# Will this change to a Trainium2 kernel pass its check?

The kernel runs 3 model parts in a row (internlm, longf, tinymoe) on the 8 cores of one Trainium2 chip. It is written with Tile and Bass and kept as a source tree under src/, which a build step joins into one file. The check builds it, runs it in the instruction-level simulator with the race detector on, and compares the outputs with a reference. The source before the change passes.

## The change

~~~diff
--- a/src/common/program.py
+++ b/src/common/program.py
@@ -11,12 +11,11 @@
         self.marks = Marks(tc)
         self.stream = Stream(tc, self.marks)
         self.flips = Banks(self.arena, [0, 1])
-        self.spread = Banks(self.arena, [2, 3, 4, 5])
         self.pairs = Banks(self.arena, [2, 3])
         self.wide = Banks(self.arena, [2, 3, 4, 5], width=2)
         self.turns = Banks(self.arena, [5, 4])
         self.mixes = Banks(self.arena, [5])
-        self.heads = Banks(self.arena, [6, 7])
+        self.heads = Banks(self.arena, [7, 6])
         self.parts = Banks(self.arena, [4, 5])
         self.far = Banks(self.arena, [6, 7])
         self.near = Banks(self.arena, [2, 3])
--- a/src/internlm/attention.py
+++ b/src/internlm/attention.py
@@ -5,7 +5,7 @@
 from src.internlm.config import HEAD, QUERIES, SCALE, TILES
 BANK_TILES = 4
 def score(k, plan, i, g):
-    ring = k.pairs if i < BANK_TILES else k.wide
+    ring = (k.pairs if i else k.parts) if i < BANK_TILES else k.wide
     out = ring.take("score", [P, i + 1, P], F32)
     query, keys = plan.qkT[:, i, g, :], plan.qkT[:, :, QUERIES, :]
     for first in range(0, i + 1, BANK_TILES):
@@ -13,21 +13,23 @@
         k.nc.tensor.matmul(out[:, first:last, :], lhsT=query, rhs=keys[:, first:last, :], start=True, stop=last <= i)
     chain(k.nc, out[:, i, :], [(k.consts.ident[:], k.consts.upto[:])], start=False)
     return out
+def score_heads(k, plan, i):
+    plan.scores[i] = [score(k, plan, i, g)[:].rearrange("t j r -> t (j r)") for g in range(QUERIES)]
 def begin_weights(k, plan, i):
-    scores = [score(k, plan, i, g)[:].rearrange("t j r -> t (j r)") for g in range(QUERIES)]
     tiles = plan.weighted[i] = [plan.weights.take() for _ in range(QUERIES)]
     flat = [t[:].rearrange("t j r -> t (j r)")[:, : (i + 1) * P] for t in tiles]
     plan.scored[i] = flat, plan.small.take()[:]
-    exponents(k.nc, flat, scores, SCALE, plan.scored[i][1])
+    exponents(k.nc, flat, plan.scores[i], SCALE, plan.scored[i][1])
 def end_weights(k, plan, i):
     normalize(k.nc, *plan.scored[i])
 def weigh(k, plan, i):
+    score_heads(k, plan, i)
     begin_weights(k, plan, i)
     end_weights(k, plan, i)
-def flip_weights(k, plan, i):
+def flip_weights(k, plan, i, engines=("dve", "act")):
     count = i + 1
     turned = plan.weightsT.take()
-    for g, engine in enumerate(("dve", "act")):
+    for g, engine in enumerate(engines):
         bank = k.turns.take("turn", [P, count, P], BF16)
         flip(k.nc, bank, [plan.weighted[i][g][:, j, :] for j in range(count)], k.consts.ident)
         copy(k.nc, engine, turned[:, :count, g, :], bank[:])
--- a/src/internlm/loads.py
+++ b/src/internlm/loads.py
@@ -13,7 +13,7 @@
         yield Load(tile, tile[:], k.ins[f"internlm_{name}"][rows, :].rearrange("(i p) e -> p i e", p=P))
 def first_loads(k, plan):
     x = [Load(plan.x[i], plan.x[i][:], k.ins["internlm_x"][i * P : (i + 1) * P, :]) for i in range(TILES)]
-    yield Load(plan.gain_row, plan.gain_row[:], k.ins["internlm_g_a"][:].unsqueeze(0), "scalar")
+    yield Load(plan.gain_raw, plan.gain_raw[:], k.ins["internlm_g_a"][:].rearrange("(p s) -> p s", s=STEPS), "scalar")
     yield x[0]
     yield from projection_loads(k, plan, 0, (1, 2))
     yield x[1]
--- a/src/internlm/output.py
+++ b/src/internlm/output.py
@@ -11,9 +11,9 @@
     bank = banks.take("share", [P, columns.stop - columns.start], F32)
     chain(k.nc, bank[:], [(plan.mixed[i][:, g, :], plan.w_o[:, g, columns]) for g in range(QUERIES)])
     return bank[:]
-def near_part(k, link, plan, i):
+def near_part(k, link, plan, i, engines=("act", "dve")):
     part = plan.near_part.take()
-    for columns, engine in zip(HALVES, ("act", "dve")):
+    for columns, engine in zip(HALVES, engines):
         copy(k.nc, engine, part[:, columns], share(k, k.parts, plan, i, columns))
     rows.scatter(link, plan.near_parts[i][:], part[:])
 def near_sum(k, link, plan, i):
@@ -33,7 +33,7 @@
     part = part[:] if i == 0 else part[:, :, FAR]
     for width, first, count, mine in ((FAR_COLUMNS, READ, BANK_OWNERS, FAR), (NEAR_COLUMNS, 0, CORES // 2, FIRST))[: 2 if i == 0 else 1]:
         for owners, columns in by_owners(first, width, count):
-            bank = share(k, k.parts, plan, i, columns)
+            bank = share(k, k.parts if i == 1 else k.far, plan, i, columns)
             copy(k.nc, engines[n % len(engines)], part[:, owners, mine], bank.rearrange("t (s c) -> t s c", c=width))
             n += 1
     link.scatter(plan.far_parts[i][:], part, "R t S c -> S t R c")
--- a/src/internlm/plan.py
+++ b/src/internlm/plan.py
@@ -1,4 +1,4 @@
-from src.common.arena import A, B, C, D, Ring
+from src.common.arena import A, C, D, Ring
 from src.common.memory import GATHERED, WORK, WORK_END, X_OWN, Y_ALL
 from src.common.types import BF16, CORES, F32, P
 from src.internlm.config import (
@@ -41,16 +41,15 @@
         self.y_far = s.take("y_far", [P, PACK], BF16, "crit2-moe")
         self.far = k.nc.dram_tensor("far", [CORES, P, PACK], BF16)
         self.first_xT = a.sbuf("first_xT", [P, STEPS, P], BF16, A + 8192, "attn1-attn2")
-        self.near_part = Ring(a, "near_part", [P, READ], BF16, B + 33_792, 2, "attn1-attn2")
-        self.far_part = Ring(a, "far_part", [P, CORES, BOTH], BF16, B + 25_600, 2, "proj1-attn2")
+        self.near_part = s.ring("near_part", [P, READ], BF16, 2, "attn1-attn2")
+        self.far_part = Ring(a, "far_part", [P, CORES, BOTH], BF16, A + 28_672, 2, "proj1-attn2")
         self.junk = Ring(a, "junk", [P, WIDTH], BF16, A + 24_576, 1, "load-attn1")
-        self.xg = Ring(a, "xg", [P, WIDTH], BF16, A + 28_672, 2, "load-attn1")
-        self.gain = a.sbuf("gain", [P, WIDTH], BF16, B + 25_600, "load-attn1")
-        self.gain_row = a.sbuf("gain_row", [1, WIDTH], BF16, B + 29_696, "load")
         s = k.area(WORK, WORK_END)
         self.angles = [
             [s.take(name, [P, len(part), HEAD // 2], BF16, "load-attn1") for name in ("cos", "sin")] for part in ANGLE_PARTS
         ]
+        self.gain_raw = s.take("gain_raw", [P, STEPS], BF16, "load")
+        self.gain = s.take("gain", [P, STEPS], F32, "load-attn1")
         self.root = s.take("root", [P, TILES], F32, "load-attn1")
         self.mean_square = s.take("mean_square", [P, TILES], F32, "load-attn1")
         self.raw = s.ring("raw", [P, TURNED, HEAD], BF16, 1, "attn1")
@@ -62,8 +61,8 @@
         self.weightsT = s.ring("weightsT", [P, TILES, QUERIES, P], BF16, 1, "attn1")
         self.small = s.ring("small", [P, 4, QUERIES], F32, 4, "attn1")
         self.mix = k.area(X_OWN, Y_ALL).ring("mix", [P, QUERIES, P], BF16, TILES, "attn1-attn2")
-        self.scaled, self.flipped, self.projected, self.raws, self.heads = {}, {}, {}, {}, {}
-        self.scored, self.weighted, self.mixed = {}, {}, {}
+        self.flipped, self.projected, self.raws, self.heads = {}, {}, {}, {}
+        self.scores, self.scored, self.weighted, self.mixed = {}, {}, {}, {}
     def angles_of(self, i):
         part = next(n for n, tiles in enumerate(ANGLE_PARTS) if i in tiles)
         return [t[:, i - ANGLE_PARTS[part][0], :] for t in self.angles[part]]
--- a/src/internlm/tokens.py
+++ b/src/internlm/tokens.py
@@ -2,18 +2,18 @@
 from src.common.evac import copy
 from src.common.norms import inverse_root, mean_square
 from src.common.pe import flip
-from src.common.types import ALU, BF16, F32, P
-from src.internlm.config import EPS, FAR_COLUMNS, NEAR_COLUMNS, READ, STEPS, WIDTH, spot
+from src.common.types import BF16, P
+from src.internlm.config import CHUNKS, EPS, FAR_COLUMNS, NEAR_COLUMNS, READ, STEPS, WIDTH, spot
 HALF = STEPS // 2
-def spread_gain(k, plan):
-    size = WIDTH // 4
-    for n in range(4):
-        columns, bank = slice(n * size, (n + 1) * size), k.spread.take("gain", [P, size], F32)
-        k.nc.tensor.matmul(bank[:], lhsT=k.consts.row(0, 1, P), rhs=plan.gain_row[:, columns], start=True, stop=True)
-        copy(k.nc, ("dve", "act")[n % 2], plan.gain[:, columns], bank[:])
-def scale_tokens(k, plan, i):
-    plan.scaled[i] = plan.xg.take()
-    k.nc.vector.tensor_tensor(plan.scaled[i][:], plan.x[i][:], plan.gain[:], ALU.mult)
+def widen_gain(k, plan):
+    k.nc.vector.tensor_copy(plan.gain[:], plan.gain_raw[:])
+def scale_weights(k, plan, chunk, weights):
+    size = STEPS // CHUNKS
+    for n in range(size):
+        gain = plan.gain[:, chunk * size + n : chunk * size + n + 1]
+        for w in weights:
+            rows = plan.w[chunk][w][:, n, :]
+            k.nc.vector.tensor_scalar_mul(rows, rows, gain)
 def statistics(k, plan, i, core):
     one = slice(i, i + 1)
     mean_square(k.nc, plan.mean_square[:, one], plan.x[i][:], WIDTH, plan.junk.take()[:])
@@ -24,7 +24,7 @@
         k.nc.gpsimd.tensor_copy(mine[:, FAR_COLUMNS:], plan.x[i][:, bass.ds(core * NEAR_COLUMNS, NEAR_COLUMNS)])
 def flip_tokens(k, plan, i):
     xT = plan.flipped[i] = plan.xT.take() if i else plan.first_xT
-    blocks = plan.scaled[i][:].rearrange("t (p s) -> t s p", s=STEPS)
+    blocks = plan.x[i][:].rearrange("t (p s) -> t s p", s=STEPS)
     for half, engine in enumerate(("dve", "act")):
         bank = k.flips.take("flip", [P, HALF, P], BF16)
         flip(k.nc, bank, [blocks[:, half * HALF + s, :] for s in range(HALF)], k.consts.ident)
--- a/src/longf/near.py
+++ b/src/longf/near.py
@@ -34,11 +34,12 @@
     row_stats(k.nc, scratch[:, 12:14], halves, scratch[:, 0:12])
     standardize(k.nc, [out[:, half] for half in HALVES], halves, scratch[:, 12:14], EPS, scratch[:, 14:17], k.consts.half[:count, :])
 def norm_mid(k, plan):
-    norm_rows(k, plan, plan.near_wide[:], plan.near_out)
+    plan.near_mid = plan.near_wide.take()
+    norm_rows(k, plan, plan.near_mid[:], plan.near_out)
 def flip_mid(k, plan):
     for h, engine in enumerate(("act", "dve")):
         bank = k.flips.take("flip", [P, STEPS // 2, NEAR], BF16)
-        flip(k.nc, bank, cut(plan.near_wide[:, HALVES[h]]), k.consts.ident)
+        flip(k.nc, bank, cut(plan.near_mid[:, HALVES[h]]), k.consts.ident)
         for n in range(STEPS // 2):
             s = h * STEPS // 2 + n
             gain, bias = norm_of(plan, "a", s)
@@ -59,10 +60,11 @@
         chain(k.nc, out[h][:, n * P : (n + 1) * P], [(plan.near_midT[:, s, :], k.consts.eighth[:])], start=False, stop=False)
 def lower(k, link, plan):
     pairs = [(plan.near_hidden[:, f, :], plan.w_down[:, f, :]) for f in range(HIDDEN_STEPS)]
+    part = plan.near_wide.take()
     for h, engine in enumerate(("act", "dve")):
         wide_chain(k, plan.near_down, pairs, False, True, [h])
-        copy(k.nc, engine, plan.near_part[:, HALVES[h]], plan.near_down[h][:])
-    rows.scatter(link, plan.near_parts[:], plan.near_part[:])
+        copy(k.nc, engine, part[:, HALVES[h]], plan.near_down[h][:])
+    rows.scatter(link, plan.near_parts[:], part[:])
 def sum_parts(k, link, plan):
     out = half_tiles(k, "near_sum", NEAR_OWN)
     wide_chain(k, out, [(plan.near_owners[:], plan.near_parts[:])], True, True)
--- a/src/longf/plan.py
+++ b/src/longf/plan.py
@@ -27,19 +27,19 @@
         s = k.area(WORK, WORK_END - 1760)
         self.mix = s.take("mix2", [P, TOKENS], BF16, "attn2-ffn2")
         self.mix_all = s.take("mix2_all", [P, CORES, OWN], BF16, "attn2-ffn2")
-        self.near_wide = s.take("near_wide", [NEAR, WIDTH], BF16, "crit2")
         self.scored, self.weighted, self.flipped = {}, {}, {}
     def _near(self, k):
         a = k.arena
         s = k.area(LATE, LATE + 4096)
         self.xT = s.ring("x2T", [P, STEPS, P], BF16, 2, "attn2-crit2")
+        self.last_xT = a.sbuf("last_x2T", [P, STEPS, P], BF16, WORK_END - 3296, "crit2")
         self.near_mix = s.take("near_mix", [P, NEAR], BF16, "attn2-crit2")
         self.near_owners = s.take("near_owners", [NEAR, NEAR_OWN], BF16, "attn2-crit2")
         self.picks = [s.take("pick", [P, NEAR], BF16, "attn2-crit2") for _ in range(2)]
         s = k.area(LATE + 4096, LATE + 8192)
         self.near_hidden = s.take("near_hidden", [P, HIDDEN_STEPS, NEAR], BF16, "crit2")
         self.near_midT = s.take("near_midT", [P, STEPS, NEAR], BF16, "crit2")
-        self.near_part = s.take("near_part", [NEAR, WIDTH], BF16, "crit2")
+        self.near_wide = s.ring("near_wide", [NEAR, WIDTH], BF16, 1, "crit2")
         s = k.area(D + 3520, D + 8192)
         self.near_mix_all = s.take("near_mix_all", [P, CORES, NEAR], BF16, "load-crit2")
         self.near_parts = s.take("near_parts", [NEAR, WIDTH], BF16, "load-crit2")
@@ -60,8 +60,9 @@
         self.y = s.take("y2", [P, HALF], BF16, "ffn2-out")
         s = k.area(WEIGHTS2 + 4608, WEIGHTS2 + 13_824)
         self.part = [s.take("part2", [P, CORES, STEPS // 2, OWN], BF16, "moe") for _ in range(2)]
-        s = k.area(GATHERED + 12_288, GATHERED + 20_480)
+        s = k.area(GATHERED, GATHERED + 6144)
         self.midT_all = s.take("mid2T_all", [P, CORES, STEPS, OWN], BF16, "ffn2")
+        s = k.area(D + 34_816, D + 36_864)
         self.x_own = s.take("x2_own", [P, HALF], BF16, "ffn2")
         self.eighth = s.take("b_down_eighth", [P, STEPS], F32, "ffn2")
         s = k.area(D + 28_672, D + 36_864)
--- a/src/longf/tokens.py
+++ b/src/longf/tokens.py
@@ -5,7 +5,7 @@
 def rows_of(before, j):
     return before.y_near[FIRST_TILE + j][:]
 def flip_tokens(k, plan, before, j):
-    plan.flipped[j] = plan.xT.take()
+    plan.flipped[j] = plan.xT.take() if j < TILES - 1 else plan.last_xT
     bank = k.flips.take("flip", [P, STEPS, P], BF16)
     flip(k.nc, bank, cut(rows_of(before, j)), k.consts.ident)
     copy(k.nc, "act" if j == TILES - 1 else "dve", plan.flipped[j][:], bank[:])
--- a/src/schedule.py
+++ b/src/schedule.py
@@ -60,8 +60,8 @@
             "load_w_o": lambda: self.load(loads1.output_loads(k, p, self.core)),
             "stats": lambda i: tokens1.statistics(k, p, i, self.pool_core),
             "flip": lambda i: tokens1.flip_tokens(k, p, i),
-            "spread_gain": lambda: tokens1.spread_gain(k, p),
-            "scale": lambda i: tokens1.scale_tokens(k, p, i),
+            "widen_gains": lambda: tokens1.widen_gain(k, p),
+            "scale": lambda c, *weights: tokens1.scale_weights(k, p, c, weights),
             "kv": kv,
             "q": q,
             "raise_heads": lambda i: qkv1.scale_heads(k, p, i),
@@ -76,9 +76,10 @@
             "weigh": lambda i: attention1.weigh(k, p, i),
             "begin_weights": lambda i: attention1.begin_weights(k, p, i),
             "end_weights": lambda i: attention1.end_weights(k, p, i),
-            "flip_weights": lambda i: attention1.flip_weights(k, p, i),
+            "flip_weights": lambda i, *engines: attention1.flip_weights(k, p, i, engines or ("dve", "act")),
+            "score": lambda i: attention1.score_heads(k, p, i),
             "mix": lambda i: attention1.mix_values(k, p, i),
-            "near_part": lambda i: output1.near_part(k, self.link, p, i),
+            "near_part": lambda i, *engines: output1.near_part(k, self.link, p, i, engines or ("act", "dve")),
             "near_sum": lambda i: output1.near_sum(k, self.link, p, i),
             "far_part": lambda i, *engines: output1.far_part(k, self.link, p, i, engines or ("act", "dve")),
             "far_sum": lambda i: output1.far_sum(k, p, i),
@@ -88,9 +89,10 @@
         }
     def longf(self):
         k, p = self.k, self.two
+        def own_links():
+            self.connect([t[:] for t in (p.mix_all, p.midT_all, *p.parts)], 4, "own")
         def last_links():
-            arrivals = (p.mix_all, p.midT_all, *p.parts, self.three.parts, self.three.y_all)
-            self.connect([*(t[:] for t in arrivals), self.one.far[:, :, :]], 8, "last")
+            self.connect([p.midT_all[:], self.three.parts[:], self.three.y_all[:], self.one.far[:, :, :]], 4, "last")
         group = attention2.near_group()
         tile = attention2.tile_group
         near_steps = (
@@ -132,7 +134,7 @@
             "flip2": lambda j: tokens2.flip_tokens(k, p, self.one, j),
             "project2": lambda j: qkv2.project(k, p, j),
             "flip_heads2": lambda j: qkv2.flip_heads(k, p, j),
-            "links": last_links,
+            "links": lambda n: (own_links, last_links)[n](),
             "load_heads": lambda: self.load(loads2.head_loads(k, p, self.pool_core)),
             "load_biases": lambda: self.load(loads2.bias_loads(k, p, self.core)),
             "load_rows": lambda: self.load(loads2.row_loads(k, p)),
--- a/src/score.py
+++ b/src/score.py
@@ -7,7 +7,8 @@
     return lambda *numbers, after=None: Step(name, numbers, after)
 stats = step("stats")
 flip = step("flip")
-spread_gain = step("spread_gain")
+widen_gains = step("widen_gains")
+score = step("score")
 scale = step("scale")
 load_w_o = step("load_w_o")
 kv = step("kv")
@@ -71,35 +72,34 @@
 load_lift = step("load_lift")
 load_lower = step("load_lower")
 INTERNLM = (
-    spread_gain(), wake(20), scale(0), flip(0), stats(0), load_w_o(), load_biases(), load_rows(), load_lift(0, 0),
-    kv(0, 0), scale(1), flip(1), stats(1), kv(0, 1), raise_key(), turn_key(), scale(2), load_heads(),
-    kv(1, 0), kv(1, 1), flip_key(), flip(2), stats(2), q(1, 0), q(1, 1), scale(3), raise_heads(1), turn(1), kv(2, 0),
-    flip(3), stats(3), kv(2, 1), flip_heads(1), q(2, 0), begin_weights(1), q(2, 1), raise_heads(2), end_weights(1), turn(2),
-    kv(3, 0), late_consts(), kv(3, 1), flip_weights(1), q(3, 0), flip_heads(2), mix(1), q(3, 1), raise_heads(3), begin_weights(2), turn(3),
-    near_part(1), q(0, 0), flip_heads(3), end_weights(2), begin_weights(3), flip_weights(2), mix(2), q(0, 1), end_weights(3),
-    flip_weights(3), near_part(2), mix(3), wake(5), near_part(3), raise_query(), turn_query(),
+    wake(36), widen_gains(), flip(0), stats(0), scale(0, 1, 2), load_w_o(), load_biases(), load_rows(), load_lift(0, 0),
+    kv(0, 0), flip(1), stats(1), scale(1, 1, 2), kv(0, 1), raise_key(), turn_key(), load_heads(),
+    kv(1, 0), kv(1, 1), flip_key(), flip(2), stats(2), scale(0, 0), q(1, 0), scale(1, 0), q(1, 1), raise_heads(1), turn(1), kv(2, 0),
+    flip(3), stats(3), kv(2, 1), flip_heads(1), q(2, 0), score(1), begin_weights(1), q(2, 1), raise_heads(2), end_weights(1), turn(2),
+    kv(3, 0), late_consts(), near_consts(), kv(3, 1), flip_weights(1), q(3, 0), flip_heads(2), mix(1), q(3, 1), raise_heads(3),
+    score(2), begin_weights(2), turn(3), near_part(1, "act", "act"), q(0, 0), flip_heads(3), end_weights(2), score(3),
+    flip_weights(2, "act", "act"), begin_weights(3), mix(2), q(0, 1), end_weights(3), flip_weights(3), near_part(2), mix(3), wake(5),
+    near_part(3), raise_query(), turn_query(),
 )
 CROSSING = (
-    near_sum(1), near_sum(2), near_sum(3), mark_sent(1), load_lift(0, 1, after=1), load_lift(1, 1), near_consts(),
-    flip2(0), stats(4), project2(0), flip2(1), scale(4), flip_heads2(0), project2(1), flip_heads2(1), flip2(2), project2(2), flip_heads2(2),
+    near_sum(1), flip(4), near_sum(2), near_sum(3), mark_sent(1), load_lift(0, 1, after=1), load_lower(0),
+    stats(4), flip2(0), project2(0), flip2(1), flip_heads2(0), project2(1), flip_heads2(1), flip2(2), project2(2), flip_heads2(2),
 )
 LONGF = (
-    near_attend(0), near_attend(1), near(0), wake(10), near_attend(2), near_attend(3), mark_sent(2), load_lower(1, after=2),
-    flip(4), kv(4, 0), kv(4, 1), flip_rows(), flip_query(),
-    near(1), q(4, 0), q(4, 1), near(2), near(3), near(4), near(5), near(6),
-    raise_heads(4), turn(4), far_part(1), flip_heads(4), far_part(2),
-    near(7), mark_sent(3), load_lift(1, 0, after=3), load_small(),
-    begin_weights(4), far_part(3), end_weights(4), flip_weights(4), weigh(0), mix(4), near_part(4), flip_weights(0), mix(0), widen_gain(),
+    near_attend(0), near_attend(1), near(0), kv(4, 0), near_attend(2), near_attend(3), mark_sent(2), load_lift(1, after=2), load_small(),
+    kv(4, 1), q(4, 0), q(4, 1), flip_rows(), flip_query(), raise_heads(4), score(0), begin_weights(0),
+    near(1), turn(4), end_weights(0), near(2), far_part(1, "act"), near(3), near(4), near(5), near(6),
+    flip_weights(0), flip_heads(4), mix(0), score(4), begin_weights(4),
+    near(7), mark_sent(3), load_lift(2, 1, after=3), load_lift(2, 0), end_weights(4), flip_weights(4), wake(8), mix(4), widen_gain(),
 )
 TINYMOE = (
-    flip3(), near_sum(4), lift(0, 0), far_part(4), lift(0, 1), far_part(0), load_lift(2, 1), lift(0, 2), flip2(3), project2(3), load_lift(2, 0),
-    far_sum(1), far_sum(2), flip_heads2(3), lift(0, 3), weigh2(0), weigh2(1), flip_weights2(0), mix2(0), far_sum(3),
-    flip_weights2(1), mix2(1), lift(1, 0), weigh2(2), far_sum(4), lift(1, 1), flip_weights2(2), mix2(2), weigh2(3), far_sum(0), load_own(), links(),
-    lift(1, 2), flip_weights2(3), mix2(3), own(0), load_lower(0), load_lift(3),
-    load_lower(2), scales(), send_far(), lift(1, 3), factors(), gate(0), gate(1),
-    spread_norm(0), spread_norm(1), lower(0), lift(2, 0), lift(2, 1), own(1), lift(2, 2), lift(2, 3), own(2), mark_sent(6),
-    load_lift(4, after=6), load_lower(3), load_lower(4), gate(2), lower(1), expert(3), own_lift(0), own_lift(1), own_lift(2),
-    own_lower(0), own_lower(1), own_lower(2), own(3), own_lower(3), own_lower(4), own_lower(5), own(4),
-    store_near(1, 2, 3, 4), store_far(), expert(4), own(5), lower(4), finish(0), own(6), own(7), finish(1), finish(2),
+    flip3(), near_part(4), lift(0, 0), scales(), lift(0, 1), far_part(2), factors(), lift(0, 2), lift(0, 3),
+    load_lift(3), near_sum(4), gate(0), weigh2(0), lift(1, 0), flip_weights2(0), far_part(3), lift(1, 1), mix2(0), weigh2(1),
+    lift(1, 2), flip_weights2(1), far_part(4), lift(1, 3), mix2(1), gate(1), flip2(3), far_part(0), load_lower(1), project2(3), lift(2, 0),
+    flip_heads2(3), lift(2, 1), load_own(), links(0), weigh2(2), weigh2(3), lift(2, 2), flip_weights2(2), lift(2, 3), flip_weights2(3),
+    mix2(2), mix2(3), own(0), load_lower(2), spread_norm(0), gate(2), spread_norm(1), lower(0), load_lift(4), load_lower(3), far_sum(1), far_sum(2), far_sum(3),
+    lower(1), far_sum(4), far_sum(0), own(1), lower(2), load_lower(4), own(2), expert(3), own_lift(0), own_lift(1), own_lift(2),
+    own_lower(0), own_lower(1), own_lower(2), own(3), own_lower(3), own_lower(4), own_lower(5), own(4), links(1), send_far(),
+    store_near(1, 2, 3, 4), expert(4), own(5), store_far(), lower(4), finish(0), own(6), own(7), finish(1), finish(2),
 )
 
--- a/src/tinymoe/plan.py
+++ b/src/tinymoe/plan.py
@@ -5,7 +5,7 @@
 MATRIX = 12_288
 PLACES = (
     (B, "load-moe", B + 2 * MATRIX, "crit2-moe"),
-    (A, "crit2-moe", A + 2 * MATRIX, "attn2-moe"),
+    (A, "crit2-moe", A + 2 * MATRIX, "crit2-moe"),
     (C + MATRIX, "ffn2-moe", C, "moe"),
     (B, "moe2", B + 2 * MATRIX, "moe2"),
     (A, "moe2", A + 2 * MATRIX, "moe2"),
@@ -18,7 +18,7 @@
             self.gate.append(a.sbuf("gate", [P, STEPS, HIDDEN], BF16, lift, lift_life))
             self.up.append(a.sbuf("up", [P, STEPS, HIDDEN], BF16, lift + MATRIX, lift_life))
             self.down.append(a.sbuf("down", [P, HIDDEN_STEPS, WIDTH], BF16, lower, lower_life))
-        s = k.area(WORK + 2048, WORK_END - 1760)
+        s = k.area(WORK + 2048, WORK_END - 3296)
         self.gated = s.ring("gated", [P, HIDDEN_STEPS, TOKENS], F32, 2, "moe-moe2")
         self.lifted = s.ring("lifted", [P, HIDDEN_STEPS, TOKENS], F32, 2, "moe-moe2")
         self.hT = s.take("hT", [P, STEPS, TOKENS], BF16, "moe-moe2")
@@ -37,7 +37,7 @@
         self.gain_raw = s.take("gain3", [P, STEPS // 2, 2], BF16, "attn2-moe2")
         self.gain = s.take("gain3_wide", [P, STEPS // 2, 2], F32, "attn2-moe2")
         self.gates = s.take("gates", [TOKENS, EXPERTS], BF16, "attn2-moe2")
-        s = k.area(GATHERED, GATHERED + 10_240)
+        s = k.area(GATHERED + 6144, GATHERED + 20_480)
         self.parts = s.take("parts3", [TOKENS, CORES, COLUMNS], BF16, "ffn2-out")
         self.y_all = s.take("y3_all", [TOKENS, CORES, COLUMNS], BF16, "ffn2-out")
         self.total = s.take("total3", [TOKENS, COLUMNS], BF16, "ffn2-out")
~~~

## Review

The diff splits the single links step into links(0) and links(1), with counts of 4 each, and moves send_far, load_lift and load_lower in src/score.py. Where are connect, mark_sent, load_lift, load_lower and the link steps defined, and which tiles do they carry?

~~~text
$ grep -rnE 'connect|mark_sent|load_lift|load_lower|last_links|send_far|store_far|own_link|def finish|near_wide|midT_all' src
src/tinymoe/output.py:10:def finish(k, link, plan):
src/score.py:33:send_far = step("send_far")
src/score.py:35:store_far = step("store_far")
src/score.py:53:mark_sent = step("mark_sent")
src/score.py:71:load_lift = step("load_lift")
src/score.py:72:load_lower = step("load_lower")
src/score.py:74:    spread_gain(), wake(20), scale(0), flip(0), stats(0), load_w_o(), load_biases(), load_rows(), load_lift(0, 0),
src/score.py:83:    near_sum(1), near_sum(2), near_sum(3), mark_sent(1), load_lift(0, 1, after=1), load_lift(1, 1), near_consts(),
src/score.py:87:    near_attend(0), near_attend(1), near(0), wake(10), near_attend(2), near_attend(3), mark_sent(2), load_lower(1, after=2),
src/score.py:91:    near(7), mark_sent(3), load_lift(1, 0, after=3), load_small(),
src/score.py:95:    flip3(), near_sum(4), lift(0, 0), far_part(4), lift(0, 1), far_part(0), load_lift(2, 1), lift(0, 2), flip2(3), project2(3), load_lift(2, 0),
src/score.py:98:    lift(1, 2), flip_weights2(3), mix2(3), own(0), load_lower(0), load_lift(3),
src/score.py:99:    load_lower(2), scales(), send_far(), lift(1, 3), factors(), gate(0), gate(1),
src/score.py:100:    spread_norm(0), spread_norm(1), lower(0), lift(2, 0), lift(2, 1), own(1), lift(2, 2), lift(2, 3), own(2), mark_sent(6),
src/score.py:101:    load_lift(4, after=6), load_lower(3), load_lower(4), gate(2), lower(1), expert(3), own_lift(0), own_lift(1), own_lift(2),
src/score.py:103:    store_near(1, 2, 3, 4), store_far(), expert(4), own(5), lower(4), finish(0), own(6), own(7), finish(1), finish(2),
src/schedule.py:34:    def connect(self, outs, sends, stream=None, spare=0):
src/schedule.py:48:        self.connect([t[:] for t in arrivals], len(arrivals), spare=LATER_SENDS)
src/schedule.py:85:            "send_far": lambda: output1.send_far(self.link, p),
src/schedule.py:87:            "store_far": lambda: output1.store_far(k, self.link, p),
src/schedule.py:91:        def last_links():
src/schedule.py:92:            arrivals = (p.mix_all, p.midT_all, *p.parts, self.three.parts, self.three.y_all)
src/schedule.py:93:            self.connect([*(t[:] for t in arrivals), self.one.far[:, :, :]], 8, "last")
src/schedule.py:124:            "mark_sent": lambda n: k.marks.pass_by(k.nc.gpsimd, n),
src/schedule.py:135:            "links": last_links,
src/schedule.py:176:            "load_lift": lambda x, *which: self.load(loads3.lift_loads(k, p, x, which or (0, 1))),
src/schedule.py:177:            "load_lower": lambda x: self.load(loads3.lower_loads(k, p, x)),
src/internlm/output.py:44:def send_far(link, plan):
src/internlm/output.py:51:def store_far(k, link, plan):
src/longf/near.py:37:    norm_rows(k, plan, plan.near_wide[:], plan.near_out)
src/longf/near.py:41:        flip(k.nc, bank, cut(plan.near_wide[:, HALVES[h]]), k.consts.ident)
src/longf/plan.py:30:        self.near_wide = s.take("near_wide", [NEAR, WIDTH], BF16, "crit2")
src/longf/plan.py:64:        self.midT_all = s.take("mid2T_all", [P, CORES, STEPS, OWN], BF16, "ffn2")
src/longf/own.py:25:    link.gather(plan.midT_all[:], plan.midT[:], "R p s t -> S p R s t")
src/longf/own.py:35:    chain(k.nc, bank[:], [(plan.w_up[:, s, f * P : (f + 1) * P], plan.midT_all[:, :, s, :]) for s in range(STEPS)])
src/longf/own.py:52:def finish(k, plan):
src/longf/own.py:63:    plan.landed = link.to_first([plan.midT_all[:]], [(lambda rank: plan.midT_all[:, rank], y)])
src/longf/own.py:71:            queue.dma_start(out=tiles[h, j][:, 1:, :], in_=plan.midT_all[mine, 1:].rearrange("p r s t -> p r (s t)"))
~~~

The grep puts connect at src/schedule.py line 34, the link setup at lines 48 and 91-93, and shows a spare count LATER_SENDS and a "last" stream name; the diff adds an "own" one. How does connect count arrivals and sends?

~~~text
$ cat -n src/schedule.py | sed -n '1,72p'
1	from contextlib import ExitStack
2	from src import score
3	from src.common.exchange import exchange
4	from src.common.pe import keep_warm
5	from src.common.program import Program
6	from src.common.types import ENGINE, F32, P
7	from src.internlm import attention as attention1
8	from src.internlm import loads as loads1
9	from src.internlm import output as output1
10	from src.internlm import qkv as qkv1
11	from src.internlm import tokens as tokens1
12	from src.internlm.plan import Plan as Plan1
13	from src.longf import attention as attention2
14	from src.longf import loads as loads2
15	from src.longf import near, own
16	from src.longf import params as params2
17	from src.longf import qkv as qkv2
18	from src.longf import tokens as tokens2
19	from src.longf.plan import Plan as Plan2
20	from src.tinymoe import experts as experts3
21	from src.tinymoe import loads as loads3
22	from src.tinymoe import output as output3
23	from src.tinymoe import tokens as tokens3
24	from src.tinymoe.pipeline import Pipeline
25	from src.tinymoe.plan import Plan as Plan3
26	LATER_SENDS = 8
27	class Schedule:
28	    def __init__(self, k):
29	        self.k = k
30	        self.one, self.two, self.three = Plan1(k), Plan2(k), Plan3(k)
31	        self.links = ExitStack()
32	        self.link = self.mark = None
33	        self.steps = self.internlm() | self.longf() | self.tinymoe()
34	    def connect(self, outs, sends, stream=None, spare=0):
35	        self.links.close()
36	        self.link = self.links.enter_context(exchange(self.k.tc, outs, sends, stream, spare))
37	    def play(self, steps):
38	        for step in steps:
39	            self.mark = step.after
40	            self.steps[step.name](*step.numbers)
41	    def load(self, loads):
42	        self.k.stream.load(loads, self.mark)
43	    def begin(self):
44	        self.load(loads1.first_loads(self.k, self.one))
45	        self.core, self.pool_core = self.k.nc.sync.partition_id(), self.k.nc.gpsimd.partition_id()
46	        one, two = self.one, self.two
47	        arrivals = (*one.near_parts.values(), *one.y_near.values(), *one.far_parts, two.near_mix_all, two.near_parts, two.near_out_rows)
48	        self.connect([t[:] for t in arrivals], len(arrivals), spare=LATER_SENDS)
49	    def internlm(self):
50	        k, p = self.k, self.one
51	        def kv(i, c):
52	            if c == 0:
53	                qkv1.open_bank(k, p, i)
54	            qkv1.project(k, p, i, c, (1, 2), c == 0, (i, c) == (0, 1))
55	        def q(i, c):
56	            if (i, c) == (0, 0):
57	                qkv1.open_bank(k, p, i)
58	            qkv1.project(k, p, i, c, (0,), (i, c) == (0, 0), c == 1)
59	        return {
60	            "load_w_o": lambda: self.load(loads1.output_loads(k, p, self.core)),
61	            "stats": lambda i: tokens1.statistics(k, p, i, self.pool_core),
62	            "flip": lambda i: tokens1.flip_tokens(k, p, i),
63	            "spread_gain": lambda: tokens1.spread_gain(k, p),
64	            "scale": lambda i: tokens1.scale_tokens(k, p, i),
65	            "kv": kv,
66	            "q": q,
67	            "raise_heads": lambda i: qkv1.scale_heads(k, p, i),
68	            "raise_key": lambda: qkv1.scale_heads(k, p, 0, qkv1.KEY),
69	            "raise_query": lambda: qkv1.scale_heads(k, p, 0, qkv1.QUERY),
70	            "turn": lambda i: qkv1.turn_heads(k, p, i),
71	            "turn_key": lambda: qkv1.turn_heads(k, p, 0, qkv1.KEY),
72	            "turn_query": lambda: qkv1.turn_heads(k, p, 0, qkv1.QUERY),
~~~

The grep shows mark_sent and links in src/schedule.py at lines 124 and 135; the hunk at line 132 edits the second. Which steps run the near and own work?

~~~text
$ cat -n src/schedule.py | sed -n '88,167p'
88	        }
89	    def longf(self):
90	        k, p = self.k, self.two
91	        def last_links():
92	            arrivals = (p.mix_all, p.midT_all, *p.parts, self.three.parts, self.three.y_all)
93	            self.connect([*(t[:] for t in arrivals), self.one.far[:, :, :]], 8, "last")
94	        group = attention2.near_group()
95	        tile = attention2.tile_group
96	        near_steps = (
97	            lambda: near.begin_projection(k, p, self.one),
98	            lambda: near.end_projection(k, p),
99	            lambda: near.norm_mid(k, p),
100	            lambda: near.flip_mid(k, p),
101	            lambda: near.lift(k, p),
102	            lambda: near.begin_lower(k, p),
103	            lambda: near.lower(k, self.link, p),
104	            lambda: near.sum_parts(k, self.link, p),
105	        )
106	        near_attention = (
107	            lambda: attention2.score_heads(k, p, group),
108	            lambda: attention2.soften(k, p, group),
109	            lambda: attention2.flip_weights(k, p, group),
110	            lambda: (attention2.mix_values(k, p, group, p.near_mix[:]), attention2.gather_near(self.link, p)),
111	        )
112	        own_steps = (
113	            lambda: attention2.scatter_own(self.link, p),
114	            lambda: own.project(k, p),
115	            lambda: own.gather_mid(k, self.link, p),
116	            lambda: own.scatter_parts(self.link, p, 0),
117	            lambda: own.scatter_parts(self.link, p, 1),
118	            lambda: own.add(k, p),
119	            lambda: own.finish(k, p),
120	            lambda: own.send(self.link, p),
121	        )
122	        return {
123	            "mark": lambda n: k.marks.pass_by(k.nc.tensor, n),
124	            "mark_sent": lambda n: k.marks.pass_by(k.nc.gpsimd, n),
125	            "hold_sends": lambda n: k.marks.hold_sends(n),
126	            "late_consts": lambda: k.consts.late(),
127	            "wake": lambda n: keep_warm(k.nc, k.flips.take("warm", [P, P], F32)[:], k.consts.ident[:], n),
128	            "warm": lambda n, bank=0: keep_warm(k.nc, k.arena.psum("warm", [P, 512], F32, bank)[:], p.w_o[:, 0, 0:512], 2 * n),
129	            "near_consts": lambda: near.constants(k, p),
130	            "flip_rows": lambda: params2.flip_rows(k, p),
131	            "spread_norm": lambda n: own.spread_norm(k, p, n),
132	            "flip2": lambda j: tokens2.flip_tokens(k, p, self.one, j),
133	            "project2": lambda j: qkv2.project(k, p, j),
134	            "flip_heads2": lambda j: qkv2.flip_heads(k, p, j),
135	            "links": last_links,
136	            "load_heads": lambda: self.load(loads2.head_loads(k, p, self.pool_core)),
137	            "load_biases": lambda: self.load(loads2.bias_loads(k, p, self.core)),
138	            "load_rows": lambda: self.load(loads2.row_loads(k, p)),
139	            "load_own": lambda: loads2.load_own_rows(k, p, self.one),
140	            "weigh2": lambda j: attention2.weigh(k, p, tile(j)),
141	            "flip_weights2": lambda j: attention2.flip_weights(k, p, tile(j)),
142	            "mix2": lambda j: attention2.mix_values(k, p, tile(j), attention2.owned(p, j)),
143	            "near_attend": lambda n: near_attention[n](),
144	            "near": lambda n: near_steps[n](),
145	            "own": lambda n: own_steps[n](),
146	            "own_lift": lambda f: own.lift(k, p, f),
147	            "own_lower": lambda s: own.lower(k, p, s),
148	        }
149	    def tinymoe(self):
150	        k, p = self.k, self.three
151	        sums, hidden = {}, {}
152	        def lift(x, *quarters):
153	            for quarter in quarters or range(4):
154	                experts3.lift(k, p, x, quarter, sums.setdefault(x, []))
155	        def gate(x):
156	            hidden[x] = experts3.gate(k, p, x, sums[x])
157	        pipeline = Pipeline(k.tc)
158	        def step(x):
159	            hidden[x] = pipeline.step(k, p, x, hidden[x - 1], self.sums)
160	        def lower(x):
161	            if x == 0:
162	                self.sums = experts3.output_banks(k)
163	            experts3.lower(k, p, x, hidden[x], self.sums)
164	        last_steps = (
165	            lambda: (output3.partial(k, p, self.sums), output3.scatter(self.link, p)),
166	            lambda: output3.finish(k, self.link, p),
167	            lambda: self.link.collect(
~~~

Lines 34-36 close the old link when a new one opens, and line 124 puts mark_sent on gpsimd; steps are played in list order with step.after as the load mark. Where does src/common/exchange.py hold its classes and functions?

~~~text
$ grep -rnE . src/common/exchange.py
1:from contextlib import contextmanager
2:from src.common import first
3:from src.common.types import CHIP
4:class Exchange:
5:    def __init__(self, tc, handle, spare):
6:        self.tc, self.handle, self.used = tc, handle, spare
7:    def _send(self, out, src, **pattern):
8:        sem = self.handle.sems[self.used]
9:        self.used += 1
10:        got = self.handle.remote_dma_broadcast_einops(out, src, remote_sem=sem, **pattern)
11:        self.handle.wait_inc(sem, got, acquire=[out])
12:    def to_first(self, wholes, pairs):
13:        sem = self.handle.sems[self.used]
14:        self.used += 1
15:        return sem, first.send(self.tc, self.handle, sem, pairs), wholes
16:    def collect(self, received, store, *queues):
17:        first.collect(self.tc, self.handle, received, store, *queues)
18:    def gather(self, out, src, pattern, **sizes):
19:        self._send(out, src, repeat=pattern, sizes=sizes)
20:    def scatter(self, out, src, pattern, **sizes):
21:        self._send(out, src, rearrange=pattern, sizes=sizes)
22:@contextmanager
23:def exchange(tc, outs, sends, stream=None, spare=0):
24:    with tc.collective(replica_groups=CHIP, shared_outs=outs, sems=sends + spare, stream=stream) as handle:
25:        yield Exchange(tc, handle, spare)
~~~

Line 157 of src/schedule.py builds Pipeline and line 159 has it take hidden[x - 1] and self.sums for expert(3) and expert(4), which the new list places among own_lift and own steps. What order, semaphores or banks does src/tinymoe/pipeline.py impose?

~~~text
$ cat -n src/tinymoe/pipeline.py | sed -n '1,60p'
1	from src.common.types import ALU, FN, P
2	from src.tinymoe.config import HIDDEN_STEPS, TOKENS
3	from src.tinymoe.experts import lift_banks, lift_matrix, lower
4	WIDE = [P, HIDDEN_STEPS, TOKENS]
5	class Pipeline:
6	    def __init__(self, tc):
7	        self.lifted, self.scaled, self.opened, self.closed, self.lowered = (
8	            tc.alloc_semaphore(f"expert_{name}") for name in ("lifted", "scaled", "opened", "closed", "lowered")
9	        )
10	    def step(self, k, plan, x, before, sums):
11	        nc = k.nc
12	        banks, gated, lifted, hidden = lift_banks(k), plan.gated.take(), plan.lifted.take(), plan.hidden.take()
13	        matrices = (plan.gate[x], plan.up[x])
14	        done = {
15	            (self.lifted, 2): list(matrices),
16	            (self.scaled, 2): [*banks, plan.root, plan.factor],
17	            (self.opened, 1): [],
18	            (self.closed, 1): [gated, lifted, hidden],
19	            (self.lowered, 1): [plan.down[x - 1], before, *sums, plan.hT],
20	        }
21	        with k.tc.tile_critical(name=f"expert_{x}", done=done):
22	            for w, bank in zip(matrices, banks):
23	                lift_matrix(k, plan, w, bank, range(HIDDEN_STEPS)).then_inc(self.lifted, 1)
24	            lower(k, plan, x - 1, before, sums).then_inc(self.lowered, 1)
25	            self._open(nc, plan, x, banks, gated, lifted, hidden)
26	        return hidden
27	    def _open(self, nc, plan, x, banks, gated, lifted, hidden):
28	        root, factor = (t.unsqueeze(1).to_broadcast(WIDE) for t in (plan.root[:], plan.factor[:, x, :]))
29	        nc.vector.wait_ge(self.lifted, 1)
30	        nc.vector.tensor_tensor(gated[:], banks[0][:], root, ALU.mult).then_inc(self.scaled, 1)
31	        nc.scalar.wait_ge(self.scaled, 1)
32	        nc.scalar.activation(gated[:], gated[:], FN.Silu).then_inc(self.opened, 1)
33	        nc.vector.wait_ge(self.lifted, 2)
34	        nc.vector.tensor_tensor(lifted[:], banks[1][:], factor, ALU.mult).then_inc(self.scaled, 1)
35	        nc.vector.wait_ge(self.scaled, 2)
36	        nc.vector.wait_ge(self.opened, 1)
37	        nc.vector.tensor_tensor(hidden[:], gated[:], lifted[:], ALU.mult).then_inc(self.closed, 1)
~~~

Line 24 of src/tinymoe/pipeline.py makes step(x) issue lower for x - 1, while the new list calls lower(2) itself before expert(3). Which start and stop flags, accumulation banks and hidden tiles do lower, gate and lift use in src/tinymoe/experts.py, imported on line 3?

~~~text
$ cat -n src/tinymoe/experts.py | sed -n '1,60p'
1	from src.common.pe import chain
2	from src.common.types import ALU, F32, FN, P
3	from src.tinymoe.config import BANK_COLUMNS, EXPERTS, HIDDEN_STEPS, SOURCE_WIDTH, STEPS, TOKENS, WIDTH
4	def lift_banks(k, count=2):
5	    return [k.lifts.take("lift", [P, HIDDEN_STEPS, TOKENS], F32) for _ in range(count)]
6	def lift_matrix(k, plan, w, bank, steps):
7	    for f in steps:
8	        last = chain(k.nc, bank[:, f, :], [(w[:, s, f * P : (f + 1) * P], plan.hT[:, s, :]) for s in range(STEPS)])
9	    return last
10	def lift(k, plan, x, quarter, sums):
11	    which, half = divmod(quarter, 2)
12	    if half == 0:
13	        sums += lift_banks(k, 1)
14	    lift_matrix(k, plan, (plan.gate, plan.up)[which][x], sums[which], (2 * half, 2 * half + 1))
15	def gate(k, plan, x, sums):
16	    nc = k.nc
17	    gated, lifted, hidden = plan.gated.take(), plan.lifted.take(), plan.hidden.take()
18	    wide = [P, HIDDEN_STEPS, TOKENS]
19	    nc.vector.tensor_tensor(gated[:], sums[0][:], plan.root[:].unsqueeze(1).to_broadcast(wide), ALU.mult)
20	    nc.scalar.activation(gated[:], gated[:], FN.Silu)
21	    nc.vector.tensor_tensor(lifted[:], sums[1][:], plan.factor[:, x, :].unsqueeze(1).to_broadcast(wide), ALU.mult)
22	    nc.vector.tensor_tensor(hidden[:], gated[:], lifted[:], ALU.mult)
23	    return hidden
24	def lower(k, plan, x, hidden, sums):
25	    if x == EXPERTS - 1:
26	        for c, bank in enumerate(sums):
27	            residual(k, plan, c, bank)
28	    for c, bank in enumerate(sums):
29	        for f in range(HIDDEN_STEPS):
30	            columns = plan.down[x][:, f, c * BANK_COLUMNS : (c + 1) * BANK_COLUMNS]
31	            first, last = (x, f) == (0, 0), (x, f) == (EXPERTS - 1, HIDDEN_STEPS - 1)
32	            end = k.nc.tensor.matmul(bank[:], lhsT=hidden[:, f, :], rhs=columns, start=first, stop=last, skip_group_check=True)
33	    return end
34	def residual(k, plan, c, bank):
35	    for at in range(0, BANK_COLUMNS, 2 * P):
36	        s = (c * BANK_COLUMNS + at) // (2 * P) % (SOURCE_WIDTH // (2 * P))
37	        for b in range(2):
38	            out = bank[:, at + b : at + 2 * P : 2]
39	            k.nc.tensor.matmul(out, lhsT=plan.yT[:, 2 * s + b, :], rhs=k.consts.eighth[:], start=False, stop=False, skip_group_check=True)
40	def output_banks(k):
41	    return [k.arena.psum("down3", [TOKENS, BANK_COLUMNS], F32, bank) for bank in (1, 6, 7)][: WIDTH // BANK_COLUMNS]
~~~

The read of src/tinymoe/pipeline.py showed a critical section with wait_ge on lifted, scaled and opened, and with these three, closed and lowered listed in done. How does src/tinymoe/plan.py place the matrices and the hidden, gated and lifted tiles, and which lifetimes bound them?

~~~text
$ cat -n src/tinymoe/plan.py | sed -n '1,60p'
1	from src.common.arena import A, B, C, D
2	from src.common.memory import GATHERED, WORK, WORK_END
3	from src.common.types import BF16, CORES, F32, P
4	from src.tinymoe.config import COLUMNS, EXPERTS, HIDDEN, HIDDEN_STEPS, SOURCE_WIDTH, STEPS, TOKENS, WIDTH
5	MATRIX = 12_288
6	PLACES = (
7	    (B, "load-moe", B + 2 * MATRIX, "crit2-moe"),
8	    (A, "crit2-moe", A + 2 * MATRIX, "attn2-moe"),
9	    (C + MATRIX, "ffn2-moe", C, "moe"),
10	    (B, "moe2", B + 2 * MATRIX, "moe2"),
11	    (A, "moe2", A + 2 * MATRIX, "moe2"),
12	)
13	class Plan:
14	    def __init__(self, k):
15	        a = k.arena
16	        self.gate, self.up, self.down = [], [], []
17	        for lift, lift_life, lower, lower_life in PLACES:
18	            self.gate.append(a.sbuf("gate", [P, STEPS, HIDDEN], BF16, lift, lift_life))
19	            self.up.append(a.sbuf("up", [P, STEPS, HIDDEN], BF16, lift + MATRIX, lift_life))
20	            self.down.append(a.sbuf("down", [P, HIDDEN_STEPS, WIDTH], BF16, lower, lower_life))
21	        s = k.area(WORK + 2048, WORK_END - 1760)
22	        self.gated = s.ring("gated", [P, HIDDEN_STEPS, TOKENS], F32, 2, "moe-moe2")
23	        self.lifted = s.ring("lifted", [P, HIDDEN_STEPS, TOKENS], F32, 2, "moe-moe2")
24	        self.hT = s.take("hT", [P, STEPS, TOKENS], BF16, "moe-moe2")
25	        self.root = s.take("root3", [P, TOKENS], F32, "moe-moe2")
26	        self.factor = s.take("factor", [P, EXPERTS, TOKENS], F32, "moe-moe2")
27	        source = SOURCE_WIDTH // P
28	        d = k.area(D + 3520, GATHERED)
29	        self.scale = d.take("scale3", [TOKENS, 1], F32, "moe")
30	        self.high = d.take("high", [TOKENS, 1], BF16, "moe")
31	        self.low = d.take("low", [TOKENS, 1], F32, "moe")
32	        self.scales = d.take("scales", [TOKENS, 2, TOKENS], BF16, "moe")
33	        self.yT = d.take("yT", [P, source, TOKENS], BF16, "moe-moe2")
34	        self.squares = d.take("squares", [P, source, TOKENS], BF16, "moe")
35	        self.hidden = k.area(D, D + 1536).ring("hidden3", [P, HIDDEN_STEPS, TOKENS], BF16, 2, "moe-moe2")
36	        s = k.area(WORK_END - 128, WORK_END)
37	        self.gain_raw = s.take("gain3", [P, STEPS // 2, 2], BF16, "attn2-moe2")
38	        self.gain = s.take("gain3_wide", [P, STEPS // 2, 2], F32, "attn2-moe2")
39	        self.gates = s.take("gates", [TOKENS, EXPERTS], BF16, "attn2-moe2")
40	        s = k.area(GATHERED, GATHERED + 10_240)
41	        self.parts = s.take("parts3", [TOKENS, CORES, COLUMNS], BF16, "ffn2-out")
42	        self.y_all = s.take("y3_all", [TOKENS, CORES, COLUMNS], BF16, "ffn2-out")
43	        self.total = s.take("total3", [TOKENS, COLUMNS], BF16, "ffn2-out")
44	        self.part = a.sbuf("part3", [TOKENS, WIDTH], BF16, C, "moe2-out")
~~~

Lines 29-33 of experts.py show lower accumulating without a guard, so lower(2) counts twice. Line 35 of plan.py gives hidden two slots, while gate(2), the third take, precedes lower(0) in the new list. What do Ring and Banks in src/common/arena.py, imported on line 1, do on a take that reuses a slot?

~~~text
$ cat -n src/common/arena.py | sed -n '1,75p'
1	from math import prod
2	from src.common.types import BYTES
3	SLOT = 36_864
4	A, B, C, D = (n * SLOT for n in range(4))
5	SMALL = 4 * SLOT
6	END = 212_800
7	BANK = 2048
8	PHASES = ("load", "attn1", "proj1", "attn2", "crit2", "ffn2", "moe", "moe2", "out")
9	def size_of(shape, dtype):
10	    return -(-prod(shape[1:]) * BYTES[dtype] // 32) * 32
11	class Arena:
12	    def __init__(self, tc, stack):
13	        self.pool = stack.enter_context(tc.sbuf_pool(name="arena", bufs=1))
14	        self.banks = stack.enter_context(tc.psum_pool(name="banks", bufs=1))
15	        self.spots = []
16	        self.count = 0
17	    def fresh(self, name):
18	        self.count += 1
19	        return f"{name}_{self.count}"
20	    def claim(self, name, at, size, life):
21	        first, last = (PHASES.index(x) for x in (life.split("-") * 2)[:2])
22	        assert at % 32 == 0 and at + size <= END, (name, at, size)
23	        for other, lo, hi, since, until in self.spots:
24	            clash = at < hi and lo < at + size and first <= until and since <= last
25	            assert not clash, f"{name} and {other} share bytes"
26	        self.spots.append((name, at, at + size, first, last))
27	    def put(self, name, shape, dtype, at):
28	        label = self.fresh(name)
29	        return self.pool.tile(list(shape), dtype, name=label, tag=label, offset=at)
30	    def sbuf(self, name, shape, dtype, at, life):
31	        self.claim(name, at, size_of(shape, dtype), life)
32	        return self.put(name, shape, dtype, at)
33	    def psum(self, name, shape, dtype, bank):
34	        assert bank + -(-prod(shape[1:]) * BYTES[dtype] // BANK) <= 8, name
35	        label = self.fresh(name)
36	        return self.banks.tile(list(shape), dtype, name=label, tag=label, offset=bank * BANK)
37	class Area:
38	    def __init__(self, arena, start, end):
39	        self.arena, self.at, self.end = arena, start, end
40	    def _room(self, name, shape, dtype, count=1):
41	        at = self.at
42	        self.at += size_of(shape, dtype) * count
43	        assert self.at <= self.end, f"{name} ends at {self.at}, past {self.end}"
44	        return at
45	    def take(self, name, shape, dtype, life):
46	        return self.arena.sbuf(name, shape, dtype, self._room(name, shape, dtype), life)
47	    def ring(self, name, shape, dtype, count, life):
48	        return Ring(self.arena, name, shape, dtype, self._room(name, shape, dtype, count), count, life)
49	class Banks:
50	    def __init__(self, arena, banks, width=1):
51	        self.arena, self.places, self.turn = arena, banks[::width], 0
52	    def take(self, name, shape, dtype):
53	        bank = self.places[self.turn % len(self.places)]
54	        self.turn += 1
55	        return self.arena.psum(name, shape, dtype, bank)
56	class Ring:
57	    def __init__(self, arena, name, shape, dtype, at, count, life):
58	        self.arena, self.name, self.shape, self.dtype, self.at, self.count, self.turn = arena, name, list(shape), dtype, at, count, 0
59	        self.size = size_of(shape, dtype)
60	        arena.claim(name, at, self.size * count, life)
61	    def take(self):
62	        at = self.at + self.size * (self.turn % self.count)
63	        self.turn += 1
64	        return self.arena.put(self.name, self.shape, self.dtype, at)
~~~

Ring.take in src/common/arena.py lines 61-64 puts a new tile at the old slot's offset, with no release of its own. Do the docs say what Tile does when a tile is placed over bytes of another tile that is read later in the program, as hidden[0] is by lower(0)?

~~~text
$ grep -rnE '([Rr]eleas|overlap|[Dd]eadlock|later tile|stale|last (use|reader)).*' docs
(library or docs, not printed)
~~~

The docs grep named docs/SKILL.md line 169, which points to a section of programming-models/02-tile.md on waits and compile-time deadlocks; it did not itself show the rule. What does that page say of tiles at one offset, releases and deadlock?

~~~text
$ grep -rnE 'offset=|[Rr]eleas|Deadlock|overlap' docs/programming-models/02-tile.md
grep: docs/programming-models/02-tile.md: No such file or directory
~~~

That path held no file, so the question stays open; the earlier results place the engine pages under docs/trainium-docs. In docs/trainium-docs/programming-models/02-tile.md, what is said of a tile read after another tile takes its bytes, named by docs/SKILL.md line 169?

~~~text
$ grep -rnE 'offset=N|offset=.*tile|[Rr]eleas.*(tile|wait|slot)|Deadlock detected|(read|access|use)[a-z]* (of |to )?(a |the )?(old|freed|released)' docs/trainium-docs/programming-models/02-tile.md
(library or docs, not printed)
~~~

02-tile.md line 48 says a first write waits for the last use of earlier tiles there, so gate(2) on nc.vector waits for lower(0). The first grep shows src/longf/own.py. Does spread_norm, which stands between the two, need nc.vector after gate(2) before lower(0) can start?

~~~text
$ cat -n src/longf/own.py | sed -n '1,75p'
1	from src.common.evac import copy
2	from src.common.norms import add_parts, scale_and_shift, standardize_pairs
3	from src.common.pe import chain, cut, flip
4	from src.common.types import ALU, BF16, CORES, F32, FN, P
5	from src.longf.config import EPS, HALF, HIDDEN_STEPS, NORMS, OWN, ROW_DOWN, ROW_NORMS, ROW_O, ROWS, ROWS_A_TILE, STEPS, TILES, TOKENS, WORKERS
6	from src.longf.params import norm_of, up_bias
7	BLOCKS = HALF // P
8	LAST = ("g_m", "b_m")
9	def project(k, plan):
10	    out = k.lone.take("out2", [P, HALF], F32)
11	    k.nc.tensor.matmul(out[:], lhsT=k.consts.ident[:], rhs=plan.x_own[:], start=True, stop=False, skip_group_check=True)
12	    pairs = [(k.consts.row(ROW_O, ROWS, OWN), plan.rows[:]), *((plan.mix_all[:, r, :], plan.w_o[:, r, :]) for r in range(WORKERS))]
13	    for n, (lhsT, w) in enumerate(pairs):
14	        for h in range(2):
15	            columns, last = w[:, h * HALF : (h + 1) * HALF], n == len(pairs) - 1
16	            k.nc.tensor.matmul(out[h * OWN : (h + 1) * OWN, :], lhsT=lhsT, rhs=columns, start=False, stop=last, skip_group_check=True)
17	    standardize_pairs(k.nc, plan.wide[:], out[:], EPS, plan.scratch.take(), k.consts.half[:])
18	def gather_mid(k, link, plan):
19	    bank = k.lone.take("flip", [P, BLOCKS, P], BF16)
20	    flip(k.nc, bank, cut(plan.wide[:]), k.consts.ident)
21	    for s in range(STEPS):
22	        h, b = divmod(s, BLOCKS)
23	        gain, bias = norm_of(plan, "a", s)
24	        scale_and_shift(k.nc, ("dve", "act")[h], plan.midT[:, s, :], bank[:, b, h * OWN : (h + 1) * OWN], gain, bias)
25	    link.gather(plan.midT_all[:], plan.midT[:], "R p s t -> S p R s t")
26	    k.nc.vector.tensor_single_scalar(plan.eighth[:], plan.params[:, 0:STEPS, ROW_DOWN], 1.0 / CORES, ALU.mult)
27	def spread_norm(k, plan, n):
28	    out = k.sums.take("spread", [P, HALF], F32)
29	    for h in range(2):
30	        row = k.consts.row(ROW_NORMS + NORMS.index(LAST[n]), ROWS, OWN)
31	        chain(k.nc, out[h * OWN : (h + 1) * OWN, :], [(row, plan.rows[:, h * HALF : (h + 1) * HALF])])
32	    copy(k.nc, "act", plan.norms[:, n, :], out[:])
33	def lift(k, plan, f):
34	    bank = k.own.take("hidden2", [P, TOKENS], F32)
35	    chain(k.nc, bank[:], [(plan.w_up[:, s, f * P : (f + 1) * P], plan.midT_all[:, :, s, :]) for s in range(STEPS)])
36	    k.nc.scalar.activation(plan.hidden[:, f, :], bank[:], FN.Gelu_apprx_tanh, bias=up_bias(plan, f))
37	def lower(k, plan, s):
38	    bank = k.own.take("down2", [P, TOKENS], F32)
39	    chain(k.nc, bank[:], [(plan.w_down[:, f, s * P : (s + 1) * P], plan.hidden[:, f, :]) for f in range(HIDDEN_STEPS)])
40	    sums, bias = bank[:].rearrange("p (r t) -> p r t", t=OWN), plan.eighth[:, s : s + 1]
41	    part = plan.part[s // BLOCKS][:, :, s % BLOCKS, :]
42	    if s % 2:
43	        k.nc.scalar.activation(part, sums, FN.Identity, bias=bias)
44	    else:
45	        k.nc.vector.tensor_scalar_add(part, sums, bias)
46	def scatter_parts(link, plan, h):
47	    link.scatter(plan.parts[h][:], plan.part[h][:].rearrange("p r s t -> p r (s t)"), "R p S c -> S p R c")
48	def add(k, plan):
49	    for h in range(2):
50	        out = plan.total[:, h * BLOCKS : (h + 1) * BLOCKS, :].rearrange("p s t -> p (s t)")
51	        add_parts(k.nc, out, plan.parts[h][:])
52	def finish(k, plan):
53	    bank = k.lone.take("rows", [P, BLOCKS, P], F32)
54	    for s in range(STEPS):
55	        h, b = divmod(s, BLOCKS)
56	        pairs = [(t[:, s, :], k.consts.ident[:]) for t in (plan.midT, plan.total)]
57	        chain(k.nc, bank[h * OWN : (h + 1) * OWN, b, :], pairs)
58	    standardize_pairs(k.nc, plan.wide[:], bank[:].rearrange("p b c -> p (b c)"), EPS, plan.scratch.take(), k.consts.half[:])
59	    for out, op, n in ((plan.wide, ALU.mult, 0), (plan.y, ALU.add, 1)):
60	        k.nc.vector.tensor_tensor(out[:], plan.wide[:], plan.norms[:, n, :], op)
61	def send(link, plan):
62	    y = plan.y[:].rearrange("p (s t) -> p s t", s=STEPS)
63	    plan.landed = link.to_first([plan.midT_all[:]], [(lambda rank: plan.midT_all[:, rank], y)])
64	def store_output(k, plan):
65	    tiles = k.outs[1][:, :].rearrange("(j r t) (h c) -> h j t r c", j=TILES, t=ROWS_A_TILE, h=2)
66	    for h, queue in enumerate((k.nc.scalar, k.nc.sync)):
67	        for j in range(TILES):
68	            at = h * OWN + j * ROWS_A_TILE
69	            mine = slice(at, at + ROWS_A_TILE)
70	            queue.dma_start(out=tiles[h, j][:, 0, :], in_=plan.y[mine, :])
71	            queue.dma_start(out=tiles[h, j][:, 1:, :], in_=plan.midT_all[mine, 1:].rearrange("p r s t -> p r (s t)"))
~~~

No: spread_norm, src/longf/own.py lines 27-32, evacuates with copy on "act", so those lines show no nc.vector step between gate(2) and lower(0). Line 24 of pipeline.py lowers x - 1 = 2 in expert(3), while the new list also has lower(2). Start is False for x = 2. Link closing, new offsets and the PSUM bank order stay open. Does the run give wrong values?

## Verdict

1. The change reorders src/score.py, moves tiles and banks, and splits links. The new TINYMOE list plays lower(0), lower(1), lower(2), then expert(3), expert(4), lower(4). The old list has lower(0), lower(1), expert(3), expert(4), lower(4), without lower(2).
2. Before, step in src/tinymoe/pipeline.py line 24 supplied lower for x - 1: expert 2 inside expert(3) and expert 3 inside expert(4). Each of the five experts entered self.sums once. The change edits neither step nor src/schedule.py lines 158-163.
3. Now lower(2) adds expert 2 and expert(3) adds it again. src/tinymoe/experts.py lines 29-32 set start at (0, 0) and stop at the last pair, so the second pass accumulates. No guard there skips a repeat. The TinyMoE output carries expert 2 twice.
4. Hidden slots: plan.hidden has two, and gate(2) now precedes lower(0). By the Tile page, gate(2)'s write on nc.vector waits for lower(0)'s read. Between them spread_norm(1) copies on act, and Silu in gate precedes the blocked write. No cycle appears in those lines. The bank of k.sums was not read.
5. Still open: closing the "own" link before own.add, the new offsets of midT_all, x_own, last_x2T and far_part, the send counts, and the new score banks. They weigh less than step 3, whose lines make it certain if the kernel runs to the end.

Forecast: wrong values.

## The check

~~~text
tile_stack_internlm_longf_tinymoe.py: 40 modules, 1563 lines
Relative error of output 0 in the simulator: 4.060e-03
Relative error of output 1 in the simulator: 7.092e-03
Relative error of output 2 in the simulator: 1.039e-01
E   AssertionError: relative error 1.039090e-01 > 2e-2 in output 2
E   assert 0.10390903034485746 < 0.02
1 failed
~~~

## Finding the cause

The run answered yes: output 2 has relative error 1.039e-01 over 2e-2, and outputs 0 and 1 are within it. Which lines of the changed src/score.py hold lower, gate and expert steps, and does lower(2) stand just once beside expert(3)?

~~~text
$ grep -rnE '[( ,](lower|gate|expert)\([0-9]\)' src/score.py
97:    load_lift(3), near_sum(4), gate(0), weigh2(0), lift(1, 0), flip_weights2(0), far_part(3), lift(1, 1), mix2(0), weigh2(1),
98:    lift(1, 2), flip_weights2(1), far_part(4), lift(1, 3), mix2(1), gate(1), flip2(3), far_part(0), load_lower(1), project2(3), lift(2, 0),
100:    mix2(2), mix2(3), own(0), load_lower(2), spread_norm(0), gate(2), spread_norm(1), lower(0), load_lift(4), load_lower(3), far_sum(1), far_sum(2), far_sum(3),
101:    lower(1), far_sum(4), far_sum(0), own(1), lower(2), load_lower(4), own(2), expert(3), own_lift(0), own_lift(1), own_lift(2),
103:    store_near(1, 2, 3, 4), expert(4), own(5), store_far(), lower(4), finish(0), own(6), own(7), finish(1), finish(2),
~~~

The grep showed lower(2) once, on line 101 of src/score.py, with expert(3) later on that line and expert(4) on line 103. The patch takes lower(2) out and leaves expert 2 to expert(3). Does output 2 then meet 2e-2, with outputs 0 and 1 still within it?

The check names output 2, relative error 1.039e-01 against 2e-2; outputs 0 and 1 pass. Line 101 of src/score.py, new in the change, plays lower(2) and then expert(3). The step of src/tinymoe/pipeline.py calls lower for x - 1 on line 24, so expert(3) runs the down projection of expert 2 again, from the same hidden tile into the same self.sums. In src/tinymoe/experts.py, line 31 sets first just for x = 0, f = 0, so both passes accumulate. The three banks receive lower(0), lower(1), expert 2 twice, expert 3 inside expert(4), and lower(4): six passes for five experts. The added lower(2) set this off.

~~~diff
--- a/src/score.py
+++ b/src/score.py
@@ -98,7 +98,7 @@
     lift(1, 2), flip_weights2(1), far_part(4), lift(1, 3), mix2(1), gate(1), flip2(3), far_part(0), load_lower(1), project2(3), lift(2, 0),
     flip_heads2(3), lift(2, 1), load_own(), links(0), weigh2(2), weigh2(3), lift(2, 2), flip_weights2(2), lift(2, 3), flip_weights2(3),
     mix2(2), mix2(3), own(0), load_lower(2), spread_norm(0), gate(2), spread_norm(1), lower(0), load_lift(4), load_lower(3), far_sum(1), far_sum(2), far_sum(3),
-    lower(1), far_sum(4), far_sum(0), own(1), lower(2), load_lower(4), own(2), expert(3), own_lift(0), own_lift(1), own_lift(2),
+    lower(1), far_sum(4), far_sum(0), own(1), load_lower(4), own(2), expert(3), own_lift(0), own_lift(1), own_lift(2),
     own_lower(0), own_lower(1), own_lower(2), own(3), own_lower(3), own_lower(4), own_lower(5), own(4), links(1), send_far(),
     store_near(1, 2, 3, 4), expert(4), own(5), store_far(), lower(4), finish(0), own(6), own(7), finish(1), finish(2),
 )
~~~

Likely the check passes: output 2 falls below 2e-2 because expert 2 enters the sums once, inside expert(3). Outputs 0 and 1 likely stay at 4.060e-03 and 7.092e-03, since the patch touches the TinyMoE sums alone.

~~~text
tile_stack_internlm_longf_tinymoe.py: 40 modules, 1563 lines
Relative error of output 0 in the simulator: 4.060e-03
Relative error of output 1 in the simulator: 7.092e-03
Relative error of output 2 in the simulator: 7.997e-03
1 passed
~~~

## Why

The changed src/score.py plays lower(2) and then expert(3). The step in src/tinymoe/pipeline.py, line 24, calls lower for x - 1, so expert(3) lowers expert 2 again, from the same hidden tile into the same self.sums. In src/tinymoe/experts.py, line 31 makes start true just for x = 0, f = 0, so both passes add up, and the sums hold expert 2 twice. The run gave output 2 a relative error of 1.039e-01 against 2e-2. With lower(2) alone removed, it fell to 7.997e-03 and the check passed; outputs 0 and 1 printed the same errors in both runs.

In these runs the list with lower(2) before expert(3) failed; the source before the change and the version that passed left the lowering of expert 2 to expert(3) and held.

Read before the verdict: src/schedule.py:1-72, src/schedule.py:88-167, src/tinymoe/pipeline.py:1-60, src/tinymoe/experts.py:1-60, src/tinymoe/plan.py:1-60, src/common/arena.py:1-75, src/longf/own.py:1-75.
